# Will this change to a Trainium2 kernel pass its check?

The kernel runs 3 model parts in a row (falcon3, mt5d, qwen306) on the 8 cores of one Trainium2 chip. It is written with Tile and Bass and kept as a source tree under src/, which a build step joins into one file. The check builds it, runs it in the instruction-level simulator with the race detector on, and compares the outputs with a reference. The source before the change passes.

## The change

~~~diff
--- a/src/mt5d/load.py
+++ b/src/mt5d/load.py
@@ -19,9 +19,8 @@
         paired(k, "w" + n, "w_" + n, 3)
 def second(k):
     plain(k, "wo", "w_o", 3)
+    paired(k, "wcq", "w_cq", 3)
 def third(k):
-    paired(k, "wcq", "w_cq", 3)
-def fourth(k):
     plain(k, "wco", "w_co", 3)
     paired(k, "gate", "w_gate")
     paired(k, "up", "w_up")
--- a/src/mt5d/qkv.py
+++ b/src/mt5d/qkv.py
@@ -40,7 +40,7 @@
     p = k.m
     k.x.gather(p.k_all[:], p.k[:].rearrange("p i n -> p (i n)"), "R p f -> S p R f")
     for u in range(2):
-        k.x.gather(p.v_all[u][:], p.v[12 * u:12 * u + 12, :], "R p f -> S (R p) f", block=u == 1)
+        k.x.gather(p.v_all[u][:], p.v[12 * u:12 * u + 12, :], "R p f -> S (R p) f")
 def query(k, name, bank, factor=None, sums=None):
     p = k.m
     w = getattr(p, name)
--- a/src/schedule.py
+++ b/src/schedule.py
@@ -60,7 +60,8 @@
         for group in (2, 3):
             load.gate_up(k, group)
         load.down(k)
-        m_load.first(k, "kv")
+        m_load.first(k, "kvq")
+        m_load.second(k)
         ffn.finish(k, lambda: tables(k, SILU))
         down.first(k)
         down.product(k, (4, 5))
@@ -70,9 +71,8 @@
     with Section(k):
         down.product(k, range(6, 13))
         k.w.hold(k.f.tile_in[9])
-        m_load.first(k, "q")
-        m_load.second(k)
         m_load.third(k)
+        q_load.keys(k, 0, 2)
     with Section(k):
         tables(k, LN_EXP)
         qkv.begin(k, reduce.add_up(k, 0, 4, k.V))
@@ -98,8 +98,8 @@
     down.send(k, 1)
     memory.tail(k)
     with Section(k):
-        m_load.fourth(k)
-        q_load.keys(k, 0, 4)
+        q_load.keys(k, 2, 8)
+        q_load.front(k)
         cross.run(k)
         out.add_to_x(k, "wco", 1)
         p.norm.begin(p.x[:], "mt5d_g_m", p.x_in)
@@ -111,8 +111,7 @@
         reduce.add_up(k, 1, 4, k.A)
     with Section(k):
         k.w.hold_for(p.h_all)
-        q_load.keys(k, 4, 8)
-        q_load.front(k)
+        q_load.values(k, 0, 5)
         m_ffn.run(k)
     m_ffn.send(k)
 def qwen306(k):
@@ -129,7 +128,7 @@
     reduce.send(k)
     with Section(k):
         k.w.hold_sent(k.m.next)
-        q_load.values(k, 0, 8)
+        q_load.values(k, 5, 8)
         q_load.rest(k)
         q_qkv.take_x(k, 4)
         warm(k, 7, 4)
~~~

## Review

Nothing has been read yet beyond the change itself, which moves weight loads between sections and drops a block argument in qkv.py. In what order does src/schedule.py run loads, holds and sends around the changed calls?

~~~text
$ cat -n src/schedule.py | sed -n '1,80p'
1	from src.common.consts import Consts
2	from src.common.exchange import Exchange
3	from src.common.kernel import Kernel
4	from src.common.lines import Section
5	from src.common.norms import Columns
6	from src.common.warm import warm
7	from src.falcon3 import attention, down, ffn, front, load, plan, reduce, wo
8	from src.mt5d import attention as m_attention, cross, ffn as m_ffn, load as m_load, memory, out, plan as m_plan, qkv, reduce as m_reduce
9	from src.qwen306 import attention as q_attention, cache, ffn as q_ffn, load as q_load, plan as q_plan, qkv as q_qkv
10	LN_EXP, SILU, GELU = "natural_log_exp_and_others", "silu_and_others", "gelu_apprx_tanh_and_others"
11	def tables(k, name):
12	    k.act.preload_act_table_set(name)
13	def falcon3(k):
14	    p = k.f
15	    with Section(k):
16	        tables(k, LN_EXP)
17	        k.rank = k.pe.partition_id()
18	        load.x(k)
19	        k.c.make(k)
20	        load.gain(k)
21	        load.turn_rows(k)
22	        k.c.load(k)
23	        k.c.load_core(k)
24	        load.qkv(k)
25	        load.wo(k)
26	        m_load.memory(k)
27	        load.gate_up(k, 0, "gate")
28	        k.c.make_rest(k)
29	        front.run(k, attention.start)
30	        front.own_x(k)
31	        warm(k, 7, 2)
32	        attention.first(k)
33	        k.section.uses("PVAG", *k.c.all)
34	    attention.send(k, 0)
35	    with Section(k):
36	        attention.second(k)
37	    attention.send(k, 1)
38	    with Section(k):
39	        memory.turn(k)
40	        warm(k, 4, 4)
41	        memory.project(k)
42	        k.w.hold(warm(k, 4, 1))
43	        load.gate_up(k, 0, "up")
44	        warm(k, 4, 9)
45	    for t in range(2):
46	        with Section(k):
47	            wo.run(k, t)
48	        wo.send(k, t)
49	    with Section(k):
50	        wo.squares(k)
51	        wo.residual(k)
52	        k.w.hold(warm(k, 4, 23))
53	        load.gate_up(k, 1)
54	    wo.send_squares(k)
55	    wo.send_residual(k)
56	    with Section(k):
57	        ffn.start(k, 0)
58	    with Section(k):
59	        ffn.start(k, 1)
60	        for group in (2, 3):
61	            load.gate_up(k, group)
62	        load.down(k)
63	        m_load.first(k, "kv")
64	        ffn.finish(k, lambda: tables(k, SILU))
65	        down.first(k)
66	        down.product(k, (4, 5))
67	    down.send(k, 0)
68	def mt5d(k):
69	    p = k.m
70	    with Section(k):
71	        down.product(k, range(6, 13))
72	        k.w.hold(k.f.tile_in[9])
73	        m_load.first(k, "q")
74	        m_load.second(k)
75	        m_load.third(k)
76	    with Section(k):
77	        tables(k, LN_EXP)
78	        qkv.begin(k, reduce.add_up(k, 0, 4, k.V))
79	        qkv.mask(k)
80	        down.product(k, (13,))
~~~

The second half of src/schedule.py holds the later changed calls. What follows the cross attention section, and which loads and holds does the qwen306 part make?

~~~text
$ cat -n src/schedule.py | sed -n '80,159p'
80	        down.product(k, (13,))
81	        factor = p.norm.factors(k.bank[5], p.small[0:32, 15:16])
82	        down.product(k, (14, 15))
83	        k.section.uses("VA", p.small)
84	    with Section(k):
85	        qkv.keys_values(k, factor)
86	    qkv.send(k)
87	    memory.send(k)
88	    with Section(k):
89	        qkv.query(k, "wq", 4, factor)
90	        warm(k, 7, 10)
91	    with Section(k):
92	        m_attention.run(k)
93	        out.add_to_x(k, "wo", 7)
94	        p.norm.begin(p.x[:], "mt5d_g_c", p.x_in, p.h)
95	        warm(k, 2, 3)
96	        qkv.query(k, "wcq", 1, sums=0)
97	        k.G.wait(p.q_in)
98	    down.send(k, 1)
99	    memory.tail(k)
100	    with Section(k):
101	        m_load.fourth(k)
102	        q_load.keys(k, 0, 4)
103	        cross.run(k)
104	        out.add_to_x(k, "wco", 1)
105	        p.norm.begin(p.x[:], "mt5d_g_m", p.x_in)
106	        p.norm.scaled(k.bank[2], p.hn[:], (3, 3))
107	        k.section.uses("V", p.hn)
108	    k.x.gather(p.h_all[:], p.hn[:].rearrange("p i n -> p (i n)"), "R p f -> S p R f")
109	    with Section(k):
110	        tables(k, GELU)
111	        reduce.add_up(k, 1, 4, k.A)
112	    with Section(k):
113	        k.w.hold_for(p.h_all)
114	        q_load.keys(k, 4, 8)
115	        q_load.front(k)
116	        m_ffn.run(k)
117	    m_ffn.send(k)
118	def qwen306(k):
119	    p = k.q
120	    with Section(k):
121	        tables(k, LN_EXP)
122	        k.pool.memset(p.qrow[:], 0.0)
123	        k.pool.memset(p.sum2[:], 0.0)
124	        p.zeroed = k.G.up(k.pool.memset(p.qpad[:], 0.0))
125	        warm(k, 5, 2)
126	        k.turner.run(k, 16, (0, 1, 2, 3, 7))
127	        reduce.rows(k, (4, 6))
128	        k.section.uses("G", p.qpad, p.qrow, p.sum2)
129	    reduce.send(k)
130	    with Section(k):
131	        k.w.hold_sent(k.m.next)
132	        q_load.values(k, 0, 8)
133	        q_load.rest(k)
134	        q_qkv.take_x(k, 4)
135	        warm(k, 7, 4)
136	        q_qkv.turn(k, *q_qkv.project(k, 5))
137	        warm(k, 7, 5)
138	        full, s2 = q_attention.scores(k)
139	        done = q_attention.rows(k, full, s2)
140	        warm(k, 5, 7)
141	        q_attention.mixed(k, done)
142	        q_ffn.parts(k, p.wo, p.mix, 2, 2, p.part[0], p.mix_in, p.w_in["wo"])
143	    q_ffn.send(k, p.sum1, p.part[0])
144	    k.is_first = k.sp.partition_id() == 0
145	    reduce.store(k)
146	    with Section(k):
147	        m_reduce.run(k, (3, 4))
148	        warm(k, 7, 4)
149	    m_reduce.send(k)
150	    with Section(k):
151	        p.x_in = q_ffn.total(k, p.sum1, 5, p.x)
152	        p.norm.begin(p.x[:], "qwen306_g_m", p.x_in, p.h)
153	        warm(k, 7, 3)
154	        hid = q_ffn.hidden(k, 6, 0, lambda: tables(k, SILU))
155	        q_ffn.parts(k, p.down, p.hid, 3, 2, p.part[1], hid, p.w_in["down"])
156	        warm(k, 7, 12)
157	    k.x.to_first(p.sum2[:], lambda r: p.sum2[:, r, :], p.part[1][:])
158	    with Section(k):
159	        y2 = q_ffn.total(k, p.sum2, 3, p.y2T)
~~~

src/schedule.py line 2 imports Exchange from src/common/exchange.py, a likely home of gather. What does the block argument of gather do, and which semaphores and waits does it bear on?

~~~text
$ cat -n src/common/exchange.py | sed -n '1,33p'
1	from concourse import mybir
2	from concourse.libnrt import ArmIdentity, get_dma_mask_from_physical
3	ARMS = 128
4	def core_of(arm, rank):
5	    first = int(arm) - int(arm) % 8
6	    chip = [ArmIdentity(first + q, n=ARMS) for q in range(8)]
7	    return next(a.pa for a in chip if a.logical % 8 == rank)
8	def route(arm, source, target):
9	    return get_dma_mask_from_physical(core_of(arm, source).phys, core_of(arm, target).phys)
10	class Exchange:
11	    def __init__(self, k, sems, shared):
12	        self.tc = k.tc
13	        self.block = k.tc.collective(replica_groups=[list(range(8))], sems=sems, shared_outs=shared)
14	        self.cc = self.block.__enter__()
15	        self.free = list(self.cc.sems)
16	    def send(self, dst, src, block, **pattern):
17	        sem = self.free.pop(0)
18	        inc = self.cc.remote_dma_broadcast_einops(dst, src, remote_sem=sem, **pattern)
19	        self.cc.wait_inc(sem, inc, acquire=[dst], block_collective=block)
20	    def gather(self, dst, src, pattern, block=False):
21	        self.send(dst, src, block, repeat=pattern)
22	    def scatter(self, dst, src, pattern, block=False):
23	        self.send(dst, src, block, rearrange=pattern)
24	    def to_first(self, dst, slot, src):
25	        sem = self.free.pop(0)
26	        for arm in self.tc.SwitchCoreId([mybir.EngineType.Pool], n=ARMS):
27	            rank, target = arm.logical % 8, core_of(arm, 0)
28	            self.cc.remote_dma(slot(rank), src, remote_sem=sem, pid=target.pnc, routing_id=target.rid,
29	                               dma_engine_mask=route(arm, rank, 0))
30	            if rank == 0:
31	                self.cc.wait_inc(sem, sum(route(arm, r, 0).bit_count() for r in range(8)), acquire=[dst])
32	    def close(self):
33	        self.block.__exit__(None, None, None)
~~~

src/schedule.py line 4 imports Section from src/common/lines.py. How does Section declare tensors and order them?

~~~text
$ cat -n src/common/lines.py | sed -n '1,49p'
1	class Counter:
2	    def __init__(self, k, name):
3	        self.sem, self.n, self.base = k.tc.alloc_semaphore(name), 0, 0
4	        k.counters.append(self)
5	    def up(self, ins, by=1):
6	        ins.then_inc(self.sem, by)
7	        self.n += by
8	        return self, self.n
9	class Line(Counter):
10	    def __init__(self, k, eng, name):
11	        super().__init__(k, name)
12	        self.eng, self.seen, self.name = eng, {}, name
13	    def wait(self, *marks):
14	        for m in marks:
15	            if m is None:
16	                continue
17	            who, n = m
18	            if n > who.base and n > self.seen.get(who, 0):
19	                self.eng.wait_ge(who.sem, n - who.base)
20	                self.seen[who] = n
21	class Section:
22	    def __init__(self, k):
23	        self.k, self.done, self.rest = k, {}, {}
24	    def __enter__(self):
25	        for c in self.k.counters:
26	            c.base = c.n
27	        self.body = self.k.tc.tile_critical(done=self.done)
28	        self.body.__enter__()
29	        self.k.section = self
30	        return self
31	    def finish(self, mark, *tensors):
32	        who, n = mark
33	        self.done.setdefault((who.sem, n - who.base), []).extend(t[:] for t in tensors)
34	    def uses(self, engines, *tensors):
35	        for t in tensors:
36	            self.rest.setdefault(id(t), (t, set()))[1].update(engines)
37	    def __exit__(self, *exc):
38	        if exc[0] is None:
39	            for c in self.k.counters:
40	                if c.n > c.base:
41	                    self.finish((c, c.n))
42	            for t, engines in self.rest.values():
43	                lines = [getattr(self.k, e) for e in engines]
44	                lines = [c for c in lines if c.n > c.base]
45	                assert lines, f"no engine of {engines} has a mark here: {t.name}"
46	                for c in lines:
47	                    self.finish((c, c.n), t)
48	        self.k.section = None
49	        return self.body.__exit__(*exc)
~~~

A load moved earlier may overwrite a live tile. Where does src/mt5d/plan.py place wcq, wco, gate, up, v_all and the other tiles, and with which spans?

~~~text
$ cat -n src/mt5d/plan.py | sed -n '1,59p'
1	from src.common.arena import BF16, F32
2	from src.common.stages import F_ATT, F_DOWN, F_DOWN2, F_FFN, F_FFN2, F_FRONT, M_CO, M_CROSS, M_FFN, M_MID, M_OUT, M_QKV, M_SELF, Q_ATT, Q_QKV
3	class Plan:
4	    def __init__(self, a):
5	        self.w_in = {}
6	        D = a.region("D")
7	        self.mem = D.take("m_mem", [128, 2, 768], BF16, (F_FRONT, F_ATT))
8	        self.memT = D.take("m_memT", [128, 6, 160], BF16, (F_FRONT, F_ATT))
9	        self.wck = D.take("m_wck", [128, 6, 384], BF16, (F_FRONT, F_ATT))
10	        self.wcv = D.take("m_wcv", [128, 6, 384], BF16, (F_FRONT, F_ATT))
11	        X = a.region("X")
12	        self.ck = X.take("m_ck", [128, 3, 160], BF16, (F_ATT, F_DOWN))
13	        self.cv = X.take("m_cv", [128, 384], BF16, (F_ATT, F_DOWN))
14	        self.cv2 = X.take("m_cv2", [32, 384], BF16, (F_ATT, F_DOWN))
15	        D = a.region("D")
16	        self.ck_all = D.take("m_ck_all", [128, 8, 480], BF16, (F_FFN, M_CROSS))
17	        self.cv_all = D.take("m_cv_all", [128, 8, 384], BF16, (F_FFN, M_CROSS))
18	        self.cv_tail = D.take("m_cv_tail", [128, 768], BF16, (F_FFN, M_CROSS))
19	        A = a.region("A")
20	        for n, last in (("wq", M_QKV), ("wk", M_QKV), ("wv", M_QKV), ("wo", M_MID), ("wcq", M_MID)):
21	            setattr(self, n, A.take("m_" + n, [128, 6, 768], BF16, (F_FFN, last)))
22	        B = a.region("B0")
23	        self.wco = B.take("m_wco", [128, 6, 768], BF16, (F_FFN2, M_CO))
24	        self.gate = B.take("m_gate", [128, 6, 256], BF16, (F_FFN2, M_FFN))
25	        self.up = B.take("m_up", [128, 6, 256], BF16, (F_FFN2, M_FFN))
26	        self.down = B.take("m_down", [128, 2, 768], BF16, (F_FFN2, M_FFN))
27	        self.k_all = B.take("m_k_all", [128, 8, 144], BF16, (M_QKV, M_SELF))
28	        self.v_all = [B.take(f"m_v_all{u}", [96, 768], BF16, (M_QKV, M_SELF)) for u in range(2)]
29	        self.h_all = B.take("m_h_all", [128, 8, 144], BF16, (M_CO, M_FFN))
30	        self.part_in = B.take("m_part_in", [128, 8, 144], BF16, (M_FFN, Q_ATT))
31	        self.next_in = B.take("m_next_in", [128, 8, 96], BF16, (M_FFN, Q_QKV))
32	        S = a.region("S", 4, 4)
33	        live = (F_DOWN2, Q_ATT)
34	        self.x = S.take("m_x", [128, 6, 32], F32, live)
35	        self.h = S.take("m_h", [128, 6, 32], BF16, live)
36	        self.hg = S.take("m_hg", [128, 6, 32], F32, live)
37	        self.sq = S.take("m_sq", [128, 6, 32], BF16, live)
38	        self.r = S.take("m_r", [128, 32], F32, live)
39	        self.q = S.take("m_q", [128, 6, 32], BF16, live)
40	        self.mix = S.take("m_mix", [128, 6, 32], BF16, live)
41	        self.mask = S.take("m_mask", [128, 192], F32, live)
42	        self.small = S.take("m_small", [128, 16], F32, live)
43	        S = a.region("S", 13, 8)
44	        self.k = S.take("m_k", [128, 6, 24], BF16, (M_QKV, M_SELF))
45	        self.v = S.take("m_v", [32, 768], BF16, (M_QKV, M_SELF))
46	        self.s = [S.take(f"m_s{i}", [128, 192], F32, (M_SELF, M_SELF)) for i in range(3)]
47	        self.p = [S.take(f"m_p{i}", [128, 192], BF16, (M_SELF, M_SELF)) for i in range(3)]
48	        self.pT = [S.take(f"m_pT{i}", [96, 2, 128], BF16, (M_SELF, M_SELF)) for i in range(3)]
49	        S = a.region("S", 13, 8)
50	        self.cp = [S.take(f"m_cp{i}", [128, 640], BF16, (M_CROSS, M_CROSS)) for i in range(3)]
51	        self.cpT = [S.take(f"m_cpT{i}", [128, 5, 128], BF16, (M_CROSS, M_CROSS)) for i in range(3)]
52	        E = a.region("E", 8, 8)
53	        self.hn = E.take("m_hn", [128, 6, 24], BF16, (M_CO, M_FFN))
54	        self.hid = E.take("m_hid", [128, 2, 192], BF16, (M_FFN, M_FFN))
55	        self.g = [E.take(f"m_g{i}", [128, 192], F32, (M_FFN, M_FFN)) for i in range(2)]
56	        self.part = E.take("m_part", [128, 8, 6, 24], BF16, (M_FFN, Q_ATT))
57	        self.next = E.take("m_next", [128, 6, 16], BF16, (M_FFN, Q_ATT))
58	        self.y1T = E.take("m_y1T", [128, 6, 24], BF16, (M_OUT, Q_ATT))
59	        self.y1r = E.take("m_y1r", [24, 768], BF16, (M_OUT, Q_ATT))
~~~

src/schedule.py loads mt5d weights beside live falcon3 tiles, held by k.f.tile_in at line 72. Where does src/falcon3/plan.py place its tiles, and with which spans?

~~~text
$ cat -n src/falcon3/plan.py | sed -n '1,54p'
1	from src.common.arena import BF16, F32
2	from src.common.stages import F_ATT, F_DOWN, F_DOWN2, F_FFN, F_FFN2, F_FRONT, F_WO, F_WO2, M_QKV, M_SELF
3	EARLY = (F_FRONT, F_FRONT)
4	class Plan:
5	    def __init__(self, a):
6	        self.tile_in = {}
7	        self.ffn_in = {}
8	        A = a.region("A")
9	        self.x_rows = A.take("f_x_rows", [128, 2, 2048], BF16, EARLY)
10	        self.xT = A.take("f_xT", [128, 16, 256], BF16, EARLY)
11	        self.wq, self.wk, self.wv = (A.take(f"f_w{n}", [128, 16, 256], BF16, EARLY) for n in "qkv")
12	        self.wo = A.take("f_wo", [128, 16, 256], BF16, (F_FRONT, F_WO2))
13	        B = a.region("B0"), a.region("B1")
14	        self.gate, self.up = ([r.take(f"f_{n}{g}", [128, 4, 1024], BF16, (F_FRONT, F_FFN)) for g in range(4)] for r, n in zip(B, ("gate", "up")))
15	        self.down = a.region("C").take("f_down", [128, 8, 2048], BF16, (F_FRONT, M_QKV))
16	        E = a.region("E")
17	        self.mix_all = [E.take(f"f_mix_all{t}", [128, 8, 256], BF16, (F_ATT, F_WO2)) for t in range(2)]
18	        self.x1_all = [E.take(f"f_x1_all{t}", [128, 8, 256], BF16, (F_WO, F_FFN2)) for t in range(2)]
19	        self.x1_own = E.take("f_x1_own", [128, 8, 64], BF16, (F_WO2, M_SELF))
20	        self.ssq_all = E.take("f_ssq_all", [8, 256], F32, (F_WO, F_FFN))
21	        E = a.region("E", 0)
22	        self.part_in = [E.take(f"f_part_in{i}", [128, 8, n], BF16, (F_DOWN, M_SELF)) for i, n in enumerate((192, 320))]
23	        E = a.region("E", 8)
24	        self.part = [E.take(f"f_part{i}", [128, 8, n], BF16, (F_DOWN, M_SELF)) for i, n in enumerate((192, 320))]
25	        self.junk = a.region("E", 8).take("f_junk", [128, 2048], BF16, EARLY)
26	        S = a.region("S", 0, 8)
27	        self.q, self.k, self.v = (S.take(f"f_{n}", [128, 2, 256], BF16, (F_FRONT, F_ATT)) for n in "qkv")
28	        self.mix = [S.take(f"f_mix{t}", [128, 256], BF16, (F_ATT, F_WO2)) for t in range(2)]
29	        self.x_ownT = S.take("f_x_ownT", [128, 2, 256], BF16, (F_FRONT, F_WO2))
30	        self.rbc = S.take("f_rbc", [128, 256], F32, (F_FRONT, F_FFN2))
31	        self.small = S.take("f_small", [128, 16], F32, (F_FRONT, F_FFN))
32	        F = a.region("S", 8, 9)
33	        self.t1, self.t2 = (F.take(f"f_t{i}", [128, 2, 256], F32, EARLY) for i in (1, 2))
34	        self.cos, self.sin = (F.take(f"f_{n}", [128, 256], F32, EARLY) for n in ("cos", "sin"))
35	        self.cos_rows, self.sin_rows = (F.take(f"f_{n}_rows", [128, 2, 128], BF16, EARLY) for n in ("cos", "sin"))
36	        self.diag = F.take("f_diag", [128, 2, 128], F32, EARLY)
37	        self.gain, self.gain_raw = F.take("f_gain", [128, 16], F32, EARLY), F.take("f_gain_raw", [128, 16], BF16, EARLY)
38	        W = a.region("S", 8, 8)
39	        self.x1f = [W.take(f"f_x1f{t}", [128, 2, 128], F32, (F_WO, F_FFN)) for t in range(2)]
40	        self.x1g = [W.take(f"f_x1g{t}", [128, 256], BF16, (F_WO, F_FFN)) for t in range(2)]
41	        self.sq = [W.take(f"f_sq{t}", [128, 256], BF16, (F_WO, F_WO2)) for t in range(2)]
42	        self.x1b = W.take("f_x1b", [128, 8, 64], BF16, (F_WO, F_FFN))
43	        self.ssq = W.take("f_ssq", [1, 256], F32, (F_WO, F_FFN))
44	        self.diag2 = W.take("f_diag2", [128, 2, 128], F32, (F_WO, F_FFN))
45	        T = a.region("S", 17, 4)
46	        self.s = [T.take(f"f_s{t}", [128, 256], F32, (F_ATT, F_ATT)) for t in range(2)]
47	        self.p = [T.take(f"f_p{t}", [128, 256], BF16, (F_ATT, F_ATT)) for t in range(2)]
48	        self.pT = [T.take(f"f_pT{t}", [128, 2, 128], BF16, (F_ATT, F_ATT)) for t in range(2)]
49	        self.hid = a.region("S", 0).take("f_hid", [128, 8, 256], BF16, (F_FFN, M_QKV))
50	        self.act = [a.region("S", 4 + 3 * t).take(f"f_act{t}", [128, 256], F32, (F_FFN, F_FFN2)) for t in range(2)]
51	        self.glu = [a.region("S", 16 + 2 * t).take(f"f_glu{t}", [128, 2, 256], F32, (F_FFN, F_FFN2)) for t in range(2)]
52	        Y = a.region("S", 8, 5)
53	        self.y0T = Y.take("f_y0T", [128, 16, 32], BF16, (F_DOWN, M_SELF))
54	        self.y0r = Y.take("f_y0r", [32, 2048], BF16, (F_DOWN, M_SELF))
~~~

The change's mt5d loads land in B0, which f_gate also uses until F_FFN, and in A, shared with f_wo; section order is also at stake. Dropping block may unorder the v gather. Where does lib/concourse define block_collective and tile_critical?

~~~text
$ grep -rnE 'block_collective|def tile_critical|def clobber_nop|def keepalive_nop|def wait_inc|def collective' lib/concourse
(library or docs, not printed)
~~~

The grep pointed to lib/concourse/tile.py lines 607 to 806 for block_collective, and to lines 727 to 806 for wait_inc itself. Who carries the wait when block_collective is false, and what limits apply to later collectives?

~~~text
$ cat -n lib/concourse/tile.py | sed -n '670,749p'
(library or docs, not printed)
~~~

Before the change, the wait on v_all[1]'s semaphore executes on Pool, and whatever the same collective sends, signals or waits for after it stays behind it on the Pool queue; without the flag the marker executes nothing itself, and later reads and writes of v_all, among others, wait for the arrivals. Open hazards: peers' bytes under memory.send, alias reads. What do src/mt5d/memory.py's sends and tail write and wait for?

~~~text
$ cat -n src/mt5d/memory.py | sed -n '1,49p'
1	from src.common.arena import BF16
2	from src.common.tokens import pairs
3	def turn(k):
4	    p, c = k.m, k.c
5	    p.memT_in = []
6	    k.P.wait(*p.w_in["mem"])
7	    for t, n, bank, line, copy in ((0, 128, 7, k.V, k.dve.tensor_copy), (1, 32, 6, k.A, k.act.copy)):
8	        b = k.bank[bank].bitcast(BF16)
9	        for j in range(6):
10	            full = k.pe.transpose(b[:, n * j:n * j + n], p.mem[0:n, t, pairs(j)], c.ident[0:n, 0:n])
11	        line.wait(k.P.up(full))
12	        p.memT_in.append(line.up(copy(p.memT[:, :, 128 * t:128 * t + n], b[:, 0:6 * n].rearrange("p (j n) -> p j n", j=6))))
13	    k.section.uses("P", p.mem, p.memT, c.ident)
14	    k.section.uses("VA", k.bank[6], k.bank[7])
15	def project(k):
16	    p = k.m
17	    k.P.wait(*p.memT_in, *p.w_in["wck"], *p.w_in["wcv"])
18	    b = k.bank[6]
19	    for m in range(3):
20	        for j in range(6):
21	            mm = k.pe.matmul(b[:, 160 * m:160 * m + 160], p.wck[:, j, 128 * m:128 * m + 128], p.memT[:, j, :],
22	                             start=m == 0 and j == 0, stop=j == 5, skip_group_check=True)
23	    p.keys_done = k.P.up(mm)
24	    k.V.wait(p.keys_done)
25	    k.V.up(k.dve.tensor_copy(p.ck[:], b[:, 0:480].rearrange("p (m n) -> p m n", m=3)))
26	    for t, n, dst, bank in ((0, 128, p.cv, 7), (1, 32, p.cv2, 5)):
27	        b = k.bank[bank]
28	        for j in range(6):
29	            mm = k.pe.matmul(b[0:n, 0:384], p.memT[:, j, 128 * t:128 * t + n], p.wcv[:, j, :], start=j == 0, stop=j == 5)
30	        k.A.wait(k.P.up(mm))
31	        k.A.up(k.act.copy(dst[:], b[0:n, 0:384]))
32	    k.section.uses("P", p.wck, p.wcv, p.memT)
33	    k.section.uses("VA", p.ck, p.cv, p.cv2, k.bank[5], k.bank[6], k.bank[7])
34	def send(k):
35	    p = k.m
36	    k.x.gather(p.ck_all[:], p.ck[:].rearrange("p m n -> p (m n)"), "R p f -> S p R f")
37	    k.x.gather(p.cv_all[:], p.cv[:], "R p f -> S p R f")
38	    k.x.gather(k.tail_all[:, :], p.cv2[:], "R p f -> S (R p) f")
39	def tail(k):
40	    p = k.m
41	    k.sp.dma_start(out=p.cv_tail[:].rearrange("p (a f) -> p a f", a=2), in_=k.tail_all[:, :].rearrange("(a p) f -> p a f", a=2))
42	def keys(k, h, lo, hi):
43	    m, i = h // 2, h % 2
44	    a, j = m // 3, m % 3
45	    return k.m.ck_all[64 * i:64 * i + 64, 4 * a:4 * a + 4, 160 * j + lo:160 * j + hi]
46	def values(k, h, tile):
47	    if tile == 4:
48	        return k.m.cv_tail[:, 64 * h:64 * h + 64]
49	    return k.m.cv_all[:, 4 * (h // 6) + tile, 64 * (h % 6):64 * (h % 6) + 64]
~~~

src/falcon3/plan.py puts f_gate in B0 at eight KiB per group, where the moved loads write. When does src/falcon3/ffn.py last read it, and at which counter is it declared finished?

~~~text
$ cat -n src/falcon3/ffn.py | sed -n '1,66p'
1	from src.common import norms
2	from src.common.kernel import ACT, ALU
3	from src.falcon3.config import DIM
4	def factor_columns(k):
5	    p = k.f
6	    b = k.bank[7]
7	    for t in range(2):
8	        mm = k.pe.matmul(b[:, 256 + t:257 + t], p.ssq_all[:, 128 * t:128 * t + 128], k.c.ones_f[0:8, 0:1], start=True, stop=True)
9	    p.factors_in = norms.rsqrt(k, p.small[:, 12:14], b[:, 256:258], DIM, k.P.up(mm))
10	def factor_rows(k):
11	    p, rows = k.f, []
12	    for t in range(2):
13	        k.P.wait(*rows)
14	        rows.append(norms.across(k, p.rbc[:, 128 * t:128 * t + 128], p.small[:, 12 + t:13 + t], p.diag2, k.bank[7], t, p.factors_in))
15	    return rows
16	def gate_up(k, m, t, group):
17	    p = k.f
18	    for i, w in enumerate((p.gate[group], p.up[group])):
19	        out = k.bank[m][:, 256 * i + 128 * t:256 * i + 128 * t + 128]
20	        for j in range(4 * group, 4 * group + 4):
21	            mm = k.pe.matmul(out, w[:, j % 4, 128 * m:128 * m + 128], p.x1_all[t][:, j // 2, 128 * (j % 2):128 * (j % 2) + 128],
22	                             start=i == 0 and j == 0 and t == 0, stop=j == 15, skip_group_check=True)
23	    return mm
24	def unit(k, m, full):
25	    p = k.f
26	    g, act = p.glu[m % 2], p.act[m % 2]
27	    last = p.hid_in[m - 2] if m >= 2 else None
28	    k.V.wait(full, *p.rows, last)
29	    scaled = k.V.up(k.dve.tensor_tensor(g[:], k.bank[m][:].rearrange("p (i n) -> p i n", i=2),
30	                                        p.rbc[:].unsqueeze(1).to_broadcast([128, 2, 256]), ALU.mult))
31	    k.A.wait(scaled, last)
32	    p.bank_free[m] = scaled
33	    return k.A.up(k.act.activation(act[:], g[:, 0, :], ACT.Silu))
34	def close(k, m, act_in):
35	    p = k.f
36	    k.V.wait(act_in)
37	    return k.V.up(k.dve.tensor_tensor(p.hid[:, m, :], p.act[m % 2][:], p.glu[m % 2][:, 1, :], ALU.mult))
38	def start(k, t):
39	    p = k.f
40	    k.P.wait(*p.ffn_in[0])
41	    for m in range(7):
42	        mm = gate_up(k, m, t, 0)
43	    k.P.up(mm)
44	    k.section.uses("P", p.gate[0], p.up[0], p.x1_all[t], *k.bank[0:7])
45	def finish(k, behind):
46	    p, acts = k.f, []
47	    p.hid_in, p.bank_free = [], {}
48	    factor_columns(k)
49	    for group in (1, 2, 3):
50	        k.P.wait(*p.ffn_in[group])
51	        for m in range(8):
52	            if group == 1 and m == 7:
53	                p.rows = factor_rows(k)
54	                behind()
55	                k.P.wait(*p.rows)
56	                for t in range(2):
57	                    gate_up(k, 7, t, 0)
58	            gate_up(k, m, 0, group)
59	            mm = gate_up(k, m, 1, group)
60	            if group == 3:
61	                acts.append(unit(k, m, k.P.up(mm)))
62	                if m:
63	                    p.hid_in.append(close(k, m - 1, acts[m - 1]))
64	    p.hid_in.append(close(k, 7, acts[7]))
65	    k.section.uses("P", *p.gate, *p.up, *p.x1_all, p.ssq_all, p.diag2, p.hid, k.c.ones_f)
66	    k.section.uses("VA", p.small, p.rbc, *p.glu, *p.act, *k.bank, k.c.ident_f, k.c.eps)
~~~

src/falcon3/ffn.py line 65 declares gate and up finished at PE's count. The early wcq shares A bytes with f_wo. How does src/falcon3/wo.py declare f_wo finished, and what feeds x1_own?

~~~text
$ cat -n src/falcon3/wo.py | sed -n '1,50p'
1	from src.common.kernel import ACT, ALU
2	from src.common.tokens import pairs
3	SPREAD = ((0, 0, 120, 0, 0, 24), (0, 120, 8, 5, 0, 8), (1, 0, 16, 5, 8, 16), (1, 16, 48, 6, 0, 24), (1, 64, 64, 0, 24, 8))
4	def run(k, t):
5	    p, c = k.f, k.c
6	    b = k.bank[t]
7	    for m in range(2):
8	        for j in range(16):
9	            mm = k.pe.matmul(b[:, 128 * m:128 * m + 128], p.wo[:, j, pairs(m)], p.mix_all[t][:, j // 2, 128 * (j % 2):128 * (j % 2) + 128],
10	                             start=j == 0 and m == 0, stop=j == 15, skip_group_check=True)
11	    half = slice(128 * t, 128 * t + 128)
12	    k.V.wait(k.P.up(mm))
13	    p.x1_in = k.V.up(k.dve.tensor_tensor(p.x1f[t][:], b[:, 0:256].rearrange("p (m n) -> p m n", m=2), p.x_ownT[:, :, half], ALU.add))
14	    gain = c.col("falcon3_g_m").rearrange("p r m -> p (r m)").unsqueeze(2).to_broadcast([128, 2, 128])
15	    k.V.wait(p.x1_in)
16	    gained = k.V.up(k.dve.tensor_tensor(p.x1g[t][:].rearrange("p (m n) -> p m n", m=2), p.x1f[t][:], gain, ALU.mult))
17	    k.A.wait(p.x1_in)
18	    p.sq_in = k.A.up(k.act.activation(p.sq[t][:], p.x1f[t][:].rearrange("p m n -> p (m n)"), ACT.Square))
19	    k.section.finish(gained, p.x1g[t])
20	    k.section.uses("P", p.wo, p.mix_all[t])
21	    k.section.uses("VA", p.x1f[t], p.sq[t], p.x_ownT, c.cols)
22	    k.section.uses("V", b)
23	def squares(k):
24	    p = k.f
25	    b = k.bank[2]
26	    k.P.wait(p.sq_in)
27	    for t in range(2):
28	        for m in range(2):
29	            mm = k.pe.matmul(b[0:1, 128 * t:128 * t + 128], k.c.ones[:, 0:1], p.sq[t][:, 128 * m:128 * m + 128],
30	                             start=t == 0 and m == 0, stop=m == 1, skip_group_check=True)
31	    k.A.wait(k.P.up(mm))
32	    k.section.finish(k.A.up(k.act.copy(p.ssq[:], b[0:1, 0:256])), p.ssq)
33	    k.section.uses("P", *p.sq, k.c.ones)
34	    k.section.uses("A", b)
35	def residual(k):
36	    p = k.f
37	    dst = p.x1b[:].rearrange("p s (m n) -> p m s n", m=2)
38	    k.G.wait(p.x1_in)
39	    for t, lo, n, s, at, w in SPREAD:
40	        for m in range(2):
41	            src = p.x1f[t][:, m, lo:lo + n].rearrange("p (s n) -> p s n", n=w)
42	            last = k.pool.tensor_copy(dst[:, m, s:s + n // w, at:at + w], src)
43	    k.section.finish(k.G.up(last), p.x1b)
44	    k.section.uses("G", *p.x1f)
45	def send(k, t):
46	    k.x.gather(k.f.x1_all[t][:], k.f.x1g[t][:], "R p f -> S p R f")
47	def send_squares(k):
48	    k.x.gather(k.f.ssq_all[:], k.f.ssq[:], "R p f -> S (R p) f")
49	def send_residual(k):
50	    k.x.scatter(k.f.x1_own[:], k.f.x1b[:], "R p S f -> S p R f", block=True)
~~~

src/falcon3/wo.py line 20 gives f_wo PE's count, and lines 38 to 50 feed the blocking x1_own scatter from x1f, behind wo's matmuls. src/schedule.py calls down.product in three sections and down.send twice. Which PE, DVE and ACT steps stand ahead of tile_in[9], and what do both sends read and write?

~~~text
$ cat -n src/falcon3/down.py | sed -n '1,39p'
1	from src.common.tokens import pairs
2	from src.falcon3.config import MT5
3	def move(k, i, b, full):
4	    p = k.f
5	    line, copy = (k.V, k.dve.tensor_copy) if i % 2 else (k.A, k.act.copy)
6	    line.wait(full)
7	    part, first = (p.part[0], 0) if i < MT5 else (p.part[1], MT5)
8	    for at, n in ((0, 24), (24, 8)):
9	        src = b[:, 8 * at:8 * at + 8 * n].rearrange("p (s n) -> p s n", s=8)
10	        to = 32 * (i - first) + at
11	        last = copy(part[:, :, to:to + n], src)
12	    p.bank_free[i % 4] = line.up(last)
13	    k.section.uses("VA", part)
14	def matmul(k, i, j):
15	    p = k.f
16	    k.P.wait(p.hid_in[j], p.down_in[j])
17	    return k.pe.matmul(k.bank[i % 4][:, 0:256], p.down[:, j, pairs(i)], p.hid[:, j, :], start=j == 0, stop=j == 7)
18	def first(k):
19	    p = k.f
20	    k.P.wait(*(p.bank_free[i] for i in range(4)))
21	    for j in range(8):
22	        for i in range(4):
23	            mm = matmul(k, i, j)
24	            if j == 7:
25	                move(k, i, k.bank[i], k.P.up(mm))
26	    k.section.uses("P", p.down)
27	def product(k, tiles):
28	    p = k.f
29	    for i in tiles:
30	        k.P.wait(p.bank_free[i % 4])
31	        for j in range(8):
32	            mm = matmul(k, i, j)
33	        p.tile_in[i] = k.P.up(mm)
34	        move(k, i, k.bank[i % 4], p.tile_in[i])
35	    k.section.uses("P", p.down, p.hid)
36	    for i in tiles:
37	        k.section.uses("V" if i % 2 else "A", k.bank[i % 4])
38	def send(k, i):
39	    k.x.scatter(k.f.part_in[i][:], k.f.part[i][:], "R p S f -> S p R f")
~~~

q_qkv take_x and attention bodies stay unread. Does the changed kernel pass the check?

## Verdict

1. The change loads wq, wo and wcq in the section that runs ffn.finish, wco, gate, up, down and two k_rows pieces one section later, the rest of k_rows and front in the cross section, five v_past pieces before m_ffn, and makes the second v_all wait non-executing.
2. Shared bytes: A's f_wo ends in an earlier section (wo.py 20). B0's f_gate is declared at PE's count (falcon3/ffn.py 65). No body that was read mixes two tenants of these A or B0 bytes.
3. Order at tile_in[9] (schedule.py 72): down.product reaches it without the moved loads; no cycle was seen.
4. The heaviest risk is the lost Pool wait: memory.send and down.send(1) write peers' D and E bytes. Their old tenants, m_mem, m_memT, m_wck, m_wcv and f_mix_all, are read by PE before x1f; the x1_own scatter still blocks (wo.py 50). v_all readers wait through acquire. h_all follows data from all cores.
5. Open: take_x in qwen306/qkv.py was not read; a failure there is weighed as unlikely.

Forecast: passes.

## The check

~~~text
tile_stack_falcon3_mt5d_qwen306.py: 41 modules, 1732 lines
Relative error of output 0 in the simulator: 4.502e-03
Relative error of output 1 in the simulator: 7.207e-03
Relative error of output 2 in the simulator: 7.343e-03
1 passed
~~~

## What the pass rests on

The changed kernel passed. It drops the wait on h_all ahead of q_load.front, so m_wq's declared count in src/mt5d/qkv.py is likely the guard of A's bytes. What does src/common/warm.py return and declare, so that an earlier PE count can be named?

~~~text
$ cat -n src/common/warm.py | sed -n '1,6p'
1	def warm(k, bank, count):
2	    k.P.wait(k.c.zero_in)
3	    for _ in range(count):
4	        mm = k.pe.matmul(k.bank[bank][:], k.c.zero[:, 0:128], k.c.zero[:], start=True, stop=True)
5	    k.section.uses("P", k.c.zero, k.bank[bank])
6	    return k.P.up(mm)
~~~

The query function hands its matmuls to columns, and the declared count of m_wq comes after them. Which PE marks does src/common/products.py set inside columns, before or after the last matmul?

~~~text
$ cat -n src/common/products.py | sed -n '1,15p'
1	from src.common.tokens import pairs
2	def plain(i):
3	    return slice(128 * i, 128 * i + 128)
4	def columns(k, bank, w, src, tiles, depth, tokens, how=pairs, at=0):
5	    for i in range(tiles):
6	        for j in range(depth):
7	            mm = k.pe.matmul(bank[:, at + tokens * i:at + tokens * i + tokens], w[:, j, how(i)], src[:, j, :],
8	                             start=at == 0 and i == 0 and j == 0, stop=j == depth - 1, skip_group_check=True)
9	    return k.P.up(mm)
10	def added(k, bank, parts, width, last=None):
11	    for s in range(8):
12	        mm = k.pe.matmul(bank[:, 0:width], k.c.ident[:], parts(s), start=s == 0, stop=s == 7 and last is None)
13	    if last is not None:
14	        mm = k.pe.matmul(bank[:, 0:width], k.c.ident[:], last, start=False, stop=True)
15	    return k.P.up(mm)
~~~

The m_wq count matters if no other wait already puts the front load behind query's matmuls. What do lines 60 to 110 of the changed src/schedule.py now place on the SP line before q_load.front?

~~~text
$ cat -n src/schedule.py | sed -n '60,118p'
60	        for group in (2, 3):
61	            load.gate_up(k, group)
62	        load.down(k)
63	        m_load.first(k, "kvq")
64	        m_load.second(k)
65	        ffn.finish(k, lambda: tables(k, SILU))
66	        down.first(k)
67	        down.product(k, (4, 5))
68	    down.send(k, 0)
69	def mt5d(k):
70	    p = k.m
71	    with Section(k):
72	        down.product(k, range(6, 13))
73	        k.w.hold(k.f.tile_in[9])
74	        m_load.third(k)
75	        q_load.keys(k, 0, 2)
76	    with Section(k):
77	        tables(k, LN_EXP)
78	        qkv.begin(k, reduce.add_up(k, 0, 4, k.V))
79	        qkv.mask(k)
80	        down.product(k, (13,))
81	        factor = p.norm.factors(k.bank[5], p.small[0:32, 15:16])
82	        down.product(k, (14, 15))
83	        k.section.uses("VA", p.small)
84	    with Section(k):
85	        qkv.keys_values(k, factor)
86	    qkv.send(k)
87	    memory.send(k)
88	    with Section(k):
89	        qkv.query(k, "wq", 4, factor)
90	        warm(k, 7, 10)
91	    with Section(k):
92	        m_attention.run(k)
93	        out.add_to_x(k, "wo", 7)
94	        p.norm.begin(p.x[:], "mt5d_g_c", p.x_in, p.h)
95	        warm(k, 2, 3)
96	        qkv.query(k, "wcq", 1, sums=0)
97	        k.G.wait(p.q_in)
98	    down.send(k, 1)
99	    memory.tail(k)
100	    with Section(k):
101	        q_load.keys(k, 2, 8)
102	        q_load.front(k)
103	        cross.run(k)
104	        out.add_to_x(k, "wco", 1)
105	        p.norm.begin(p.x[:], "mt5d_g_m", p.x_in)
106	        p.norm.scaled(k.bank[2], p.hn[:], (3, 3))
107	        k.section.uses("V", p.hn)
108	    k.x.gather(p.h_all[:], p.hn[:].rearrange("p i n -> p (i n)"), "R p f -> S p R f")
109	    with Section(k):
110	        tables(k, GELU)
111	        reduce.add_up(k, 1, 4, k.A)
112	    with Section(k):
113	        k.w.hold_for(p.h_all)
114	        q_load.values(k, 0, 5)
115	        m_ffn.run(k)
116	    m_ffn.send(k)
117	def qwen306(k):
118	    p = k.q
~~~

Lines 88 to 102 put m_wq's last reads in the section at line 88 and q_load.front in the one at line 100, with no hold between on the SP line. Does the race detector in lib/concourse judge missing order by clocks, or by overlapping times?

~~~text
$ grep -rnE 'RaceCondition|vector.?clock|happens.before' lib/concourse
(library or docs, not printed)
~~~

The match list named the detector's stubs but did not show how missing order is judged. The patch declares m_wq finished at a warm matmul ahead of its reads, leaving wcq as it was. Does the kernel then fail, and with which exception?

The final PE count in the section at src/schedule.py line 88 tells later accesses that query has read m_wq. In the changed kernel q_load.front at line 102 loads q_wq, q_wk and q_wv on the first 8 KiB of m_wq's bytes in A, without the wait on h_all that stood before it. With m_wq declared at an earlier warm matmul, the SP loads need not wait for query's matmuls. The likely failure is a data race between the PE reads of m_wq and the DMA writes.

~~~diff
--- a/src/mt5d/qkv.py
+++ b/src/mt5d/qkv.py
@@ -48,6 +48,6 @@
         factor = p.norm.factors(k.bank[sums])
     k.P.wait(p.norm.ready, *p.w_in[name])
     p.q_in = factored(k, p.q[:], bank, columns(k, k.bank[bank], w, p.h, 6, 6, 32, plain), factor)
-    k.section.uses("P", w, p.h)
+    k.section.uses("P", p.h, *([w] if name == "wcq" else []))
     k.section.uses("V", p.q, p.r, k.bank[bank])
 
--- a/src/schedule.py
+++ b/src/schedule.py
@@ -86,6 +86,7 @@
     qkv.send(k)
     memory.send(k)
     with Section(k):
+        k.section.finish(warm(k, 7, 1), p.wq)
         qkv.query(k, "wq", 4, factor)
         warm(k, 7, 10)
     with Section(k):
~~~

The build succeeds, and the run likely stops with RaceCondition between query's matmuls on m_wq and the q_wq, q_wk or q_wv load in the cross section.

~~~text
tile_stack_falcon3_mt5d_qwen306.py: 41 modules, 1733 lines
E   concourse.bass_interp.WorkerRaceCondition: Worker process crashed during simulation: 1 (exit code 1), 2 (exit code 1), 3 (exit code 1), 4 (exit code 1), 5 (exit code 1), 6 (exit code 1), 7 (exit code 1), 8 (exit code 1)
E   Worker 1 raised bass_rust.RaceCondition: Single-core race (core 0)
E   WRITE(timed_kernel/q_wq_239) without proper synchronization with prior op READ(timed_kernel/m_wq_183) which is PE instruction #1024, but this WRITE is only synchronized with PE instructions through #1023. The current op is SDMA packets on HWDGE queue of SP (qSPDynamicHW) engines 0,1,2,3,4,5,6,7,8,9,10,11,12,13,14,15 (#60 on engine 0).
E   Prior Instruction I-1929 :  PE Matmult wait:S[w0]>=160 out=[dt.float32@bank4_set:[[512, 128], [1, 32]]] in=[dt.bfloat16@timed_kernel/m_h_199_set:[[192, 128], [1, 32]], dt.bfloat16@timed_kernel/m_wq_183_set:[[4608, 128], [1, 128]]] start_tensor_calc=True stop_tensor_calc=False tile_size=(128, 128) tile_position=(0, 0)  layer=timed_kernel
E   Current Instruction I-2196 :  SP DMACopy wait:S[pe]>=74 out=[dt.bfloat16@timed_kernel/q_wq_239_set:[[2048, 128], [512, 4], [1, 512]]] in=[dt.bfloat16@qwen306_w_q_set:[[512, 128], [65536, 4], [1, 512]]] queue=qSPDynamicHW mode=Copy oob_is_err=True cce_op=AluOpType.bypass single_packet=False ant_dge_precooked=True  update:S[w3]+=16 layer=timed_kernel
E   Prior READ AP: PhysicalAccessPattern(ap=[[4608, 128], [1, 128]], offset=0, dtype=dt.bfloat16, dynamic_ap_info=None, memref='timed_kernel/m_wq_183', memsetref='timed_kernel/m_wq_183_set', shape_register=None, bass_ap=None)
E   Current WRITE AP: PhysicalAccessPattern(ap=[[2048, 128], [512, 4], [1, 512]], offset=0, dtype=dt.bfloat16, dynamic_ap_info=None, memref='timed_kernel/q_wq_239', memsetref='timed_kernel/q_wq_239_set', shape_register=None, bass_ap=None)
E   Shadow view of prior READ:1197
E   Shadow view of current WRITE:1600
E   Prior Instruction Traceback:
E     File "test_sim_stack_falcon3_mt5d_qwen306.py", line 1161, in test_tile_stack_falcon3_mt5d_qwen306
E       _rtest()
E     File "test_sim_stack_falcon3_mt5d_qwen306.py", line 867, in test_tile_stack_falcon3_mt5d_qwen306
E       _ret = tile_stack_falcon3_mt5d_qwen306_kernel(tc, ins, outs)
E     File "src/main.py:6, in tile_stack_falcon3_mt5d_qwen306_kernel
E       schedule__run(tc, ins, outs)
E     File "src/schedule.py:175, in schedule__run
E       schedule__mt5d(k)
E     File "src/schedule.py:90, in schedule__mt5d
E       mt5d_qkv__query(k, "wq", 4, factor)
E     File "src/mt5d/qkv.py:50, in mt5d_qkv__query
E       p.q_in = mt5d_qkv__factored(k, p.q[:], bank, common_products__columns(k, k.bank[bank], w, p.h, 6, 6, 32, common_products__plain), factor)
E     File "src/common/products.py:7, in common_products__columns
E       mm = k.pe.matmul(bank[:, at + tokens * i:at + tokens * i + tokens], w[:, j, how(i)], src[:, j, :],
E   Current Instruction Traceback:
E     File "test_sim_stack_falcon3_mt5d_qwen306.py", line 1161, in test_tile_stack_falcon3_mt5d_qwen306
E       _rtest()
E     File "test_sim_stack_falcon3_mt5d_qwen306.py", line 867, in test_tile_stack_falcon3_mt5d_qwen306
E       _ret = tile_stack_falcon3_mt5d_qwen306_kernel(tc, ins, outs)
E     File "src/main.py:6, in tile_stack_falcon3_mt5d_qwen306_kernel
E       schedule__run(tc, ins, outs)
E     File "src/schedule.py:175, in schedule__run
E       schedule__mt5d(k)
E     File "src/schedule.py:103, in schedule__mt5d
E       qwen306_load__front(k)
E     File "src/qwen306/load.py:18, in qwen306_load__front
E       qwen306_load__paired(k, n, "w_" + n[1:])
E     File "src/qwen306/load.py:4, in qwen306_load__paired
E       k.q.w_in[name] = [k.w.load(dst, dst[:].rearrange("p (c m) n -> p c (m n)", m=2), src)]
E     File "src/common/stream.py:13, in load
E       mark = slot.up(self.line.eng.dma_start(out=dst, in_=src), 16)
E   caused by RuntimeError: in instruction I-2196: OpDebugInfo(OpDebugInfoData { op_name: None, tensorizer_id: None, filename: Some("tile_stack_falcon3_mt5d_qwen306.py"), lineno: Some(106), bass_funcname: Some("common_stream__Stream.load"), kernel_name: Some("test_tile_stack_falcon3_mt5d_qwen306:timed_kernel"), 
E   (The other workers' errors are in this exception's `raised`, and on stderr.)
1 failed
~~~

## Why

With q_load.front moved into the cross section of src/schedule.py, the hold_for on h_all no longer stands ahead of it. Its load of q_wq writes bytes that m_wq also holds. In the version that passed, Section.uses in query lists m_wq at PE's last count of its section, after the matmuls that read it. The last patch lists m_wq at a warm matmul before query instead, and the run stopped with RaceCondition: the SP load of q_wq waited for pe>=74 and was synchronized with PE instructions through #1023, while #1024 read m_wq. No run isolates the other moved loads, the dropped block flag or the earlier hold on h_all. In these runs, loading q_wq over m_wq held with m_wq listed at a PE count after query's matmuls, and raced with it listed at one before them.

Read before the verdict: src/schedule.py:1-80, src/schedule.py:80-159, src/common/exchange.py:1-33, src/common/lines.py:1-49, src/mt5d/plan.py:1-59, src/falcon3/plan.py:1-54, lib/concourse/tile.py:670-749, src/mt5d/memory.py:1-49, src/falcon3/ffn.py:1-66, src/falcon3/wo.py:1-50, src/falcon3/down.py:1-39.
